# Will this change to a Trainium2 kernel pass its check?

The kernel runs 3 model parts in a row (gptneo, yuan, nllbd) on the 8 cores of one Trainium2 chip. It is written with Tile and Bass and kept as a source tree under src/, which a build step joins into one file. The check builds it, runs it in the instruction-level simulator with the race detector on, and compares the outputs with a reference. The source before the change passes.

## The change

~~~diff
--- a/src/common/exchange.py
+++ b/src/common/exchange.py
@@ -3,7 +3,7 @@
 SLOTS = ["sent"]
 ARRIVED = 16
 LANDING = ["g_got", "y0", "y_mix", "n_got", "n_mixes", "n_parts"]
-FIRST_ARRIVED = 3 * 16 + 4 * 8
+FIRST_ARRIVED = 1 + 3 * 16 + 4 * 8
 def opened(core, slots):
     return core.tc.collective(replica_groups=[list(range(8))], sems=len(slots), shared_outs=[core.mem[n] for n in LANDING])
 def gather(core, out, own, arrived, sent):
@@ -23,7 +23,7 @@
         if rank:
             pool.remote_dma(out[:, rank], own, sem[name + "_first"], sem[name + "_left"], to.pnc, to.rid, mask)
         else:
-            pool.tensor_copy(out[:, 0], own)
+            pool.tensor_copy(out[:, 0], own).then_inc(sem[name + "_first"], 1)
 def settle(core, name):
     pool, sem = core.nc.gpsimd, core.sem
     for rank, mask, _ in arms(core):
--- a/src/common/memory.py
+++ b/src/common/memory.py
@@ -2,11 +2,12 @@
 from src.common.types import F32, U8
 class Memory:
     def __init__(self, nc):
-        self.nc, self.placed = nc, {}
+        self.nc, self.placed, self.named = nc, {}, set()
         slab = nc.alloc_sbuf_tensor("arena", [128, TOP], U8)
         self.base = nc.lookup_mls(slab).memorylocations[0].addr
         self.banks = [nc.alloc_psum_tensor(f"bank{i}", [128, 512], F32) for i in range(8)]
     def __getitem__(self, name):
+        self.named.add(name)
         if name not in self.placed:
             if name in SBUF:
                 at, shape, dtype = SBUF[name]
@@ -14,6 +15,9 @@
             else:
                 self.placed[name] = self.in_bank(*PSUM[name])
         return self.placed[name]
+    def whole(self, name):
+        self.named.add(name)
+        return self.banks[PSUM[name][0]][:]
     def in_bank(self, bank, shape, dtype):
         flat = self.banks[bank][:]
         flat = flat if dtype == F32 else flat.bitcast(dtype)
@@ -23,4 +27,8 @@
         dims = "abc"[: len(shape)]
         sizes = dict(zip(dims, shape))
         return flat[:, :n].rearrange(f"p ({' '.join(dims)}) -> p {' '.join(dims)}", **sizes)
+    def touched(self):
+        names = sorted(self.named)
+        banks = {PSUM[n][0] for n in names if n in PSUM}
+        return [self.placed[n] for n in names if n in SBUF] + [self.banks[b][:] for b in sorted(banks)]
 
--- a/src/common/warm.py
+++ b/src/common/warm.py
@@ -1,8 +1,6 @@
-from src.common.arena import PSUM
-from src.common.types import F32
 def run(core, n, bank, data):
     pe, mem = core.nc.tensor, core.mem
-    out = mem.in_bank(PSUM[bank][0], (512,), F32)
+    out = mem.whole(bank)
     for _ in range(n):
         pe.matmul(out, mem["ident"], data, start=True, stop=True)
 
--- a/src/main.py
+++ b/src/main.py
@@ -22,8 +22,12 @@
             schedule.run(core)
         with tc.tile_critical(name="decode", sync_engine=EngineType.Pool):
             schedule.decode(core)
-        with tc.tile_critical(name="finish", sync_engine=EngineType.Pool):
+        done = {}
+        mem.named.clear()
+        with tc.tile_critical(name="finish", sync_engine=EngineType.Pool, done=done):
             schedule.finish(core)
+            nc.gpsimd.nop().then_inc(core.sem["n_end"], 1)
+            done[core.sem["n_end"], 1] = mem.touched()
         tc.no_sync_barrier()
     nc.sync.dma_start(outs[0][:, :], mem["y0"].rearrange("p r f -> p (r f)"))
     for c in range(2):
--- a/src/nllbd/plan.py
+++ b/src/nllbd/plan.py
@@ -3,7 +3,7 @@
 from src.yuan.plan import NEXT, SOURCES
 SEMS = ["n_gb", "n_rows", "n_rowa", "n_rowv", "n_mem", "n_meme", "n_pay", "n_payt", "n_paye", "n_payc", "n_stat", "n_u", "n_post"]
 SEMS += ["n_flip", "n_flipe", "n_sc", "n_max", "n_exp", "n_prob", "n_pt", "n_pte", "n_ptv", "n_mix", "n_mixe", "n_x", "n_xc", "n_xs"]
-SEMS += ["n_ht", "n_hida", "n_hidv", "n_dn", "n_dna", "n_dnv", "n_y2", "n_y2e", "n_clear", "n_y1_left", "n_y2_left"]
+SEMS += ["n_ht", "n_hida", "n_hidv", "n_dn", "n_dna", "n_dnv", "n_y2", "n_y2e", "n_end", "n_clear", "n_y1_left", "n_y2_left"]
 SLOTS = [f"n_pay_{s}" for s in SITES] + ["n_mix_a", "n_mix_c", "n_parts"]
 REMOTE = ["n_y1_first", "n_y2_first"]
 MEM, W_CK, W_CV = (SOURCES + i for i in range(3))
~~~

## Review

How does src/main.py arrange the critical sections, the barrier and the output DMAs after the finish section?

~~~text
$ cat -n src/main.py | sed -n '1,60p'
1	from concourse.mybir import EngineType
2	from src import schedule
3	from src.common import exchange
4	from src.common.core import Core
5	ALL = ("core_a", "core_b", "hbm")
6	def input_shard_spec():
7	    cols, rows, vec = (None, ALL), (ALL, None), (ALL,)
8	    spec = {"gptneo_w_up": cols, "gptneo_b_up": vec, "gptneo_b_down": vec, "gptneo_w_down": rows}
9	    spec |= {f"yuan_w_{n}": cols for n in "qkv"}
10	    spec |= {f"yuan_{n}_past": (None, ALL, None, None) for n in "kv"}
11	    for n in ("q", "k", "v", "o", "cq", "ck", "cv", "co", "up", "down"):
12	        spec[f"nllbd_w_{n}"] = rows if n == "down" else cols
13	        spec[f"nllbd_b_{n}"] = vec
14	    return spec
15	def tile_stack_gptneo_yuan_nllbd_kernel(tc, ins, outs):
16	    nc = tc.nc
17	    core = Core(tc, ins, schedule.SEMS, schedule.REMOTE)
18	    mem = core.mem
19	    with exchange.opened(core, schedule.SLOTS) as cc:
20	        core.open(cc, schedule.SLOTS)
21	        with tc.tile_critical(name="layers"):
22	            schedule.run(core)
23	        with tc.tile_critical(name="decode", sync_engine=EngineType.Pool):
24	            schedule.decode(core)
25	        with tc.tile_critical(name="finish", sync_engine=EngineType.Pool):
26	            schedule.finish(core)
27	        tc.no_sync_barrier()
28	    nc.sync.dma_start(outs[0][:, :], mem["y0"].rearrange("p r f -> p (r f)"))
29	    for c in range(2):
30	        half = outs[1][:, 1024 * c : 1024 * c + 1024].rearrange("p (r f) -> p r f", r=8)
31	        nc.sync.dma_start(half, mem["y1"][:, :, 128 * c : 128 * c + 128])
32	    nc.scalar.dma_start(outs[2][:, :], mem["y2"].rearrange("p r f -> p (r f)"))
~~~

src/main.py lines 25 to 32 show the finish section, a no_sync_barrier and then three groups of output DMAs on sync and scalar reading y0, y1 and y2. Where does src/ name FIRST_ARRIVED, the _first semaphores, gather, settle and the clear semaphore?

~~~text
$ grep -rnE 'FIRST_ARRIVED|_first|_left|exchange\.|n_clear|gather\(|settle\(|ARRIVED' src
src/main.py:19:    with exchange.opened(core, schedule.SLOTS) as cc:
src/gptneo/reduce.py:2:from src.common.exchange import ARRIVED, gather, scatter
src/gptneo/reduce.py:16:    pe.wait_ge(sem["g_parts"], ARRIVED)
src/gptneo/reduce.py:21:    gather(core, mem["y0"], mem["y0_own"], "g_y0_all", "sent")
src/nllbd/norm.py:2:from src.common.exchange import ARRIVED, gather
src/nllbd/norm.py:22:        pool.wait_ge(sem["n_clear"], 2)
src/nllbd/norm.py:23:    gather(core, mem["n_got"].bitcast(F32), pay.bitcast(F32), f"n_pay_{SITES[i]}", "sent")
src/nllbd/norm.py:30:    dve.wait_ge(sem[f"n_pay_{site}"], ARRIVED)
src/nllbd/norm.py:32:    pe.wait_ge(sem[f"n_pay_{site}"], ARRIVED)
src/nllbd/reduce.py:2:from src.common.exchange import ARRIVED, settle, to_first
src/nllbd/reduce.py:14:    pe.wait_ge(sem["n_parts"], ARRIVED)
src/nllbd/reduce.py:19:    to_first(core, mem["y2"], mem["n_y2_own"], "n_y2")
src/nllbd/reduce.py:20:    settle(core, "n_y2")
src/nllbd/reduce.py:26:        pool.memset(mem[name].bitcast(F32), 0.0).then_inc(sem["n_clear"], 1)
src/nllbd/plan.py:1:from src.common.exchange import ARRIVED
src/nllbd/plan.py:6:SEMS += ["n_ht", "n_hida", "n_hidv", "n_dn", "n_dna", "n_dnv", "n_y2", "n_y2e", "n_clear", "n_y1_left", "n_y2_left"]
src/nllbd/plan.py:8:REMOTE = ["n_y1_first", "n_y2_first"]
src/nllbd/plan.py:20:    return loads + [(core.mem["n_w_cq"], rows(core, "cq"), [("y_mixes", ARRIVED)])]
src/nllbd/plan.py:22:    return [(core.mem["n_w_" + n], rows(core, n), [(f"n_pay_{site}", ARRIVED)]) for n in {"a": ("o", "up"), "c": ("co", "down")}[site]]
src/nllbd/attend.py:46:    gather(core, mem["n_mixes"], mem["n_mix_own"], ("n_mix_a", "n_mix_c")[i], "sent")
src/nllbd/residual.py:2:from src.common.exchange import ARRIVED
src/nllbd/residual.py:16:    pe.wait_ge(sem[("n_mix_a", "n_mix_c")[i]], ARRIVED)
src/schedule.py:12:SLOTS = exchange.SLOTS + gptneo.SLOTS + yuan.SLOTS + nllbd.SLOTS
src/schedule.py:87:    exchange.settle(core, "n_y1")
src/common/exchange.py:4:ARRIVED = 16
src/common/exchange.py:6:FIRST_ARRIVED = 3 * 16 + 4 * 8
src/common/exchange.py:9:def gather(core, out, own, arrived, sent):
src/common/exchange.py:20:def to_first(core, out, own, name):
src/common/exchange.py:24:            pool.remote_dma(out[:, rank], own, sem[name + "_first"], sem[name + "_left"], to.pnc, to.rid, mask)
src/common/exchange.py:27:def settle(core, name):
src/common/exchange.py:30:        pool.wait_ge(sem[name + ("_left" if rank else "_first")], mask.bit_count() if rank else FIRST_ARRIVED)
src/yuan/output.py:3:from src.common.exchange import ARRIVED, to_first
src/yuan/output.py:8:    pool.wait_ge(sem["g_y0_all"], ARRIVED)
src/yuan/output.py:22:    pe.wait_ge(sem["y_mixes"], ARRIVED)
src/yuan/output.py:28:    to_first(core, core.mem["y1"], core.mem["y1_own"], "n_y1")
src/yuan/values.py:29:    gather(core, core.mem["y_mix"].rearrange("p r h b -> p r (h b)"), own, "y_mixes", "sent")
src/yuan/project.py:2:from src.common.exchange import ARRIVED
src/yuan/project.py:13:    pe.wait_ge(sem["g_y0_all"], ARRIVED)
src/yuan/project.py:15:    act.wait_ge(sem["g_y0_all"], ARRIVED)
~~~

FIRST_ARRIVED is used at src/common/exchange.py line 30 alone in src/; settle is called at src/schedule.py line 87 and src/nllbd/reduce.py line 20. Which calls make up run and decode?

~~~text
$ cat -n src/schedule.py | sed -n '1,80p'
1	from src.common import consts, exchange, stream, vectors, warm
2	from src.gptneo import down, norm, reduce, up
3	from src.gptneo import plan as gptneo
4	from src.nllbd import attend, ffn, prepare, queries, residual, sources
5	from src.nllbd import norm as norms
6	from src.nllbd import plan as nllbd
7	from src.nllbd import reduce as total
8	from src.yuan import keys, output, project, rotary, scores, softmax, values
9	from src.yuan import plan as yuan
10	SEMS = consts.NAMES + stream.RING_NAMES + vectors.NAMES + gptneo.SEMS + yuan.SEMS + nllbd.SEMS
11	REMOTE = nllbd.REMOTE
12	SLOTS = exchange.SLOTS + gptneo.SLOTS + yuan.SLOTS + nllbd.SLOTS
13	def run(core):
14	    gptneo.load_input(core)
15	    vectors.load(core)
16	    mem, sync = core.mem, core.nc.sync
17	    stream.issue(core, sync, gptneo.stream(core), gptneo.UP)
18	    stream.issue(core, sync, yuan.stream(core, sync.partition_id(), nllbd.sources(core), nllbd.projections(core)), gptneo.END)
19	    consts.build(core)
20	    norm.run(core)
21	    pid = core.nc.gpsimd.partition_id()
22	    gptneo.own_input(core, pid)
23	    vectors.own_gains(core, pid)
24	    consts.build_late(core)
25	    up.run(core)
26	    vectors.spread_turns(core)
27	    down.run(core)
28	    reduce.send_parts(core)
29	    keys.transpose(core, range(0, 8))
30	    reduce.run(core)
31	    output.residual(core, pid)
32	    keys.transpose(core, range(8, 16))
33	    warm.run(core, 16, "y_sc0", mem["y_k0"][:, 0, :])
34	    project.run(core)
35	    rotary.turn(core)
36	    rotary.flip(core)
37	    prepare.columns(core)
38	    for n in range(16, 32):
39	        scores.cached(core, 0, [2 * n - 32, 2 * n - 31])
40	        keys.transpose(core, [n])
41	    scores.new(core)
42	    rotary.expand(core, 1)
43	    softmax.run(core, 0)
44	    scores.cached(core, 1, range(16))
45	    softmax.new_value(core, 0)
46	    sources.flip(core)
47	    scores.cached(core, 1, range(16, 32))
48	    sources.keys(core)
49	    values.run(core, 0, range(2))
50	    softmax.run(core, 1)
51	    values.close(core, 0)
52	    softmax.new_value(core, 1)
53	    values.run(core, 1, range(3))
54	    values.close(core, 1)
55	    values.send(core)
56	    prepare.rows(core, 0)
57	    warm.run(core, 5, "warm", core.mem["y_v1"][:, 0, :])
58	    output.run(core, 0)
59	    norms.send(core, 0, core.mem["y1_own"][:, 0:128], core.mem["y1_own"][:, 0:128])
60	def decode(core):
61	    mem = core.mem
62	    w = mem["n_w_qkv"].rearrange("p r n -> p (r n)")[:, 0:512]
63	    stream.issue(core, core.nc.scalar, nllbd.late(core, "a"), nllbd.W_O)
64	    warm.run(core, 8, "n_rowp", w)
65	    norms.project(core, 0)
66	    total.clear(core)
67	    queries.run(core, 0)
68	    attend.run(core, 0)
69	    prepare.rows(core, 1)
70	    output.run(core, 1)
71	    warm.run(core, 4, "n_pt0", w)
72	    residual.add(core, 0)
73	    norms.send(core, 1, mem["n_x"], mem["n_x_bf"])
74	    residual.keep(core, 0)
75	    stream.issue(core, core.nc.scalar, nllbd.late(core, "c"), nllbd.W_CO)
76	    sources.values(core)
77	    warm.run(core, 4, "n_pt0", w)
78	    norms.project(core, 1)
79	    output.send(core)
80	    queries.run(core, 1)
~~~

settle is called at src/nllbd/reduce.py line 20, after to_first at line 19. What engine work and waits surround these two calls?

~~~text
$ cat -n src/nllbd/reduce.py | sed -n '1,40p'
1	from src.common import products
2	from src.common.exchange import ARRIVED, settle, to_first
3	from src.common.types import F32
4	from src.common.vectors import WIDTHS, first
5	def run(core):
6	    nc, mem, sem = core.nc, core.mem, core.sem
7	    pe, dve, pool = nc.tensor, nc.vector, nc.gpsimd
8	    acc, at = mem["n_y"], first(WIDTHS, "nllbd_b_down")
9	    pe.wait_ge(sem["n_xc"], 4)
10	    products.row(core, acc, mem["brow"][0:1, at : at + 128])
11	    products.add(core, acc, [mem["n_x_bf"]])
12	    pe.wait_ge(sem["n_x"], 2)
13	    products.add(core, acc, [mem["n_x_lo"]])
14	    pe.wait_ge(sem["n_parts"], ARRIVED)
15	    products.add(core, acc, [mem["n_parts"][:, r, :] for r in range(8)], stop=True).then_inc(sem["n_y2"], 1)
16	    dve.wait_ge(sem["n_y2"], 1)
17	    dve.tensor_copy(mem["n_y2_own"], acc).then_inc(sem["n_y2e"], 1)
18	    pool.wait_ge(sem["n_y2e"], 1)
19	    to_first(core, mem["y2"], mem["n_y2_own"], "n_y2")
20	    settle(core, "n_y2")
21	    pool.wait_ge(sem["sent"], 144)
22	def clear(core):
23	    pool, mem, sem = core.nc.gpsimd, core.mem, core.sem
24	    pool.wait_ge(sem["y_out"], 1)
25	    for name in ("y1", "y2"):
26	        pool.memset(mem[name].bitcast(F32), 0.0).then_inc(sem["n_clear"], 1)
~~~

The change passes done= to tc.tile_critical. Hazards so far: the counts on n_y1_first and n_y2_first with a local rise added, the outputs missed by done, aliasing of named tiles, and the exit of engines other than Pool. Which pages of docs/ speak of tile_critical or done=?

~~~text
$ grep -rnE 'done=|tile_critical|no_sync_barrier' docs
(library or docs, not printed)
~~~

In src/schedule.py output.send stands at line 79 and the settle call at line 87. What does finish run, in what order?

~~~text
$ cat -n src/schedule.py | sed -n '79,110p'
79	    output.send(core)
80	    queries.run(core, 1)
81	    attend.run(core, 1)
82	    prepare.rows(core, 2)
83	    warm.run(core, 2, "warm", w)
84	    residual.add(core, 1)
85	    norms.send(core, 2, mem["n_x"], mem["n_x_bf"])
86	    residual.keep(core, 1)
87	    exchange.settle(core, "n_y1")
88	def finish(core):
89	    w = core.mem["n_w_qkv"].rearrange("p r n -> p (r n)")[:, 0:512]
90	    warm.run(core, 8, "warm", w)
91	    norms.project(core, 2)
92	    ffn.run(core)
93	    warm.run(core, 9, "n_rowp", w)
94	    total.run(core)
~~~

docs/trainium-docs/programming-models/02-tile.md speaks of critical sections and done= at lines 118 to 182. Which rules does that section set for done=, left-out tensors and the exit?

~~~text
$ cat -n docs/trainium-docs/programming-models/02-tile.md | sed -n '116,182p'
(library or docs, not printed)
~~~

finish, at src/schedule.py lines 88 to 94, runs warm, norms.project, ffn and total.run. norms.project and norms.send lie in src/nllbd/norm.py. Which engines and tiles do they use?

~~~text
$ cat -n src/nllbd/norm.py | sed -n '1,70p'
1	from src.common import products
2	from src.common.exchange import ARRIVED, gather
3	from src.common.norm import aggregate
4	from src.common.types import ACT, ALU, F32
5	from src.nllbd.config import BEFORE, COL, EPS, PIECES, POSTS, SITES, US, WIDTH
6	def send(core, i, x, x_bf):
7	    nc, mem, sem = core.nc, core.mem, core.sem
8	    pe, act, dve, pool = nc.tensor, nc.scalar, nc.vector, nc.gpsimd
9	    pay = mem["n_pay"]
10	    for eng in (pe, dve):
11	        eng.wait_ge(*((sem["y_y1"], 1) if i == 0 else (sem["n_xc"], 2 * i - (eng is pe))))
12	    for eng in (act, dve):
13	        eng.wait_ge(sem["sent"], 16 * BEFORE[i])
14	    pe.transpose(mem["n_payp"], x_bf, mem["ident"]).then_inc(sem["n_payt"], 1)
15	    act.wait_ge(sem["gown"], 1)
16	    act.wait_ge(sem["n_payt"], i + 1)
17	    act.activation(pay[:, 0:128], mem["n_payp"], ACT.Copy, scale=mem["gown"][:, i : i + 1]).then_inc(sem["n_paye"], 1)
18	    dve.bn_stats(pay.bitcast(F32)[:, 64:70], x).then_inc(sem["n_pay"], 1)
19	    pool.wait_ge(sem["n_paye"], i + 1)
20	    pool.wait_ge(sem["n_pay"], i + 1)
21	    if i == 1:
22	        pool.wait_ge(sem["n_clear"], 2)
23	    gather(core, mem["n_got"].bitcast(F32), pay.bitcast(F32), f"n_pay_{SITES[i]}", "sent")
24	def project(core, i):
25	    nc, mem, sem = core.nc, core.mem, core.sem
26	    pe, dve = nc.tensor, nc.vector
27	    site = SITES[i]
28	    got, small, u, z = mem["n_got"], mem["small"], (mem["n_u0"], mem["n_u1"]), mem["n_z"]
29	    w, rows = mem[("n_w_qkv", "n_w_cq", "n_w_up")[i]], mem["n_rows"][:, :, COL[site] : COL[site] + WIDTH[site]]
30	    dve.wait_ge(sem[f"n_pay_{site}"], ARRIVED)
31	    aggregate(core, got.bitcast(F32)[:, :, 64:70], small[:, 16:18], EPS, small[:, 18:20], "n_stat", 3 * i)
32	    pe.wait_ge(sem[f"n_pay_{site}"], ARRIVED)
33	    dve.wait_ge(sem["n_rowa"], i + 1)
34	    dve.wait_ge(sem["n_rowv"], i + 1)
35	    for j, (a, b) in enumerate(PIECES[i]):
36	        at = POSTS[i] + 2 * j
37	        products.chain(core, u[j][:, : b - a], [(got[:, r, 0:128], w[:, r, a:b]) for r in range(8)]).then_inc(sem["n_u"], 1)
38	        dve.wait_ge(sem["n_u"], US[i] + j + 1)
39	        dve.scalar_tensor_tensor(z[:, a:b], rows[:, 0, a:b], small[:, 16:17], u[j][:, : b - a], ALU.mult, ALU.subtract, reverse1=True).then_inc(sem["n_post"], 1)
40	        dve.wait_ge(sem["n_post"], at + 1)
41	        dve.wait_ge(sem["n_stat"], 3 * i + 3)
42	        dve.scalar_tensor_tensor(mem["n_out"][:, a:b], z[:, a:b], small[:, 19:20], rows[:, 1, a:b], ALU.mult, ALU.add).then_inc(sem["n_post"], 1)
~~~

finish runs ffn.run before total.run. Which tiles, engines and semaphores does the ffn code use?

~~~text
$ cat -n src/nllbd/ffn.py | sed -n '1,60p'
1	from src.common.exchange import scatter
2	from src.common.stream import RING, RING_NAMES
3	from src.common.types import ACT, ALU
4	from src.nllbd.plan import W_DOWN
5	def run(core):
6	    nc, mem, sem = core.nc, core.mem, core.sem
7	    pe, act, dve, pool = nc.tensor, nc.scalar, nc.vector, nc.gpsimd
8	    for c in range(2):
9	        pe.wait_ge(sem["n_post"], 8 + 2 * c)
10	        for m in range(2):
11	            block = mem["n_out"][:, 256 * c + 128 * m : 256 * c + 128 * m + 128]
12	            x = pe.transpose(mem[f"n_htp{c}"][:, m, :], block, mem["ident"])
13	        x.then_inc(sem["n_ht"], 1)
14	    act.wait_ge(sem["n_ht"], 1)
15	    act.activation(mem["n_hidT"][:, 0:2, :], mem["n_htp0"], ACT.Relu).then_inc(sem["n_hida"], 1)
16	    dve.wait_ge(sem["n_ht"], 2)
17	    dve.tensor_scalar(mem["n_hidT"][:, 2:4, :], mem["n_htp1"], 0.0, None, ALU.max).then_inc(sem["n_hidv"], 1)
18	    pe.wait_ge(sem[RING_NAMES[W_DOWN % RING]], 16 * (W_DOWN // RING + 1))
19	    for m in range(4):
20	        pe.wait_ge(sem["n_hida" if m < 2 else "n_hidv"], 1)
21	        for n in range(2):
22	            x = pe.matmul(mem[f"n_dn{n}"], mem["n_hidT"][:, m, :], mem["n_w_down"][:, m, 512 * n : 512 * n + 512], start=m == 0, stop=m == 3)
23	            if m == 3:
24	                x.then_inc(sem["n_dn"], 1)
25	    part = mem["n_part"].rearrange("p s f -> p (s f)")
26	    act.wait_ge(sem["n_dn"], 1)
27	    act.copy(part[:, 0:512], mem["n_dn0"]).then_inc(sem["n_dna"], 1)
28	    dve.wait_ge(sem["n_dn"], 2)
29	    dve.tensor_copy(part[:, 512:1024], mem["n_dn1"]).then_inc(sem["n_dnv"], 1)
30	    pool.wait_ge(sem["n_dna"], 1)
31	    pool.wait_ge(sem["n_dnv"], 1)
32	    scatter(core, mem["n_parts"], mem["n_part"], "n_parts", "sent")
~~~

The change adds n_end to SEMS and named to the memory object. How does Memory place tiles before the change?

~~~text
$ cat -n src/common/memory.py | sed -n '1,40p'
1	from src.common.arena import PSUM, SBUF, TOP
2	from src.common.types import F32, U8
3	class Memory:
4	    def __init__(self, nc):
5	        self.nc, self.placed = nc, {}
6	        slab = nc.alloc_sbuf_tensor("arena", [128, TOP], U8)
7	        self.base = nc.lookup_mls(slab).memorylocations[0].addr
8	        self.banks = [nc.alloc_psum_tensor(f"bank{i}", [128, 512], F32) for i in range(8)]
9	    def __getitem__(self, name):
10	        if name not in self.placed:
11	            if name in SBUF:
12	                at, shape, dtype = SBUF[name]
13	                self.placed[name] = self.nc.alloc_sbuf_tensor_at(name, [128, *shape], dtype, offset=self.base + at)[:]
14	            else:
15	                self.placed[name] = self.in_bank(*PSUM[name])
16	        return self.placed[name]
17	    def in_bank(self, bank, shape, dtype):
18	        flat = self.banks[bank][:]
19	        flat = flat if dtype == F32 else flat.bitcast(dtype)
20	        n = 1
21	        for d in shape:
22	            n *= d
23	        dims = "abc"[: len(shape)]
24	        sizes = dict(zip(dims, shape))
25	        return flat[:, :n].rearrange(f"p ({' '.join(dims)}) -> p {' '.join(dims)}", **sizes)
~~~

The section on critical sections says that the compile is refused if done= lists memory other than a tile whose bytes overlap those of a pool, or those of a tensor to which it is no alias; src/common/memory.py line 6 places the slab named arena under every tensor of line 13. The hazards are that refusal, a local rise on a fresh semaphore, and a missing drain. Where do the docs treat alloc_sbuf_tensor_at and aliases?

~~~text
$ grep -rnE 'alloc_sbuf_tensor_at|not its alias|fresh=|fresh semaphore' docs
(library or docs, not printed)
~~~

The grep in docs/ pointed to 02-tile.md at line 323, on aliases inside an otherwise unused tensor. What does that line say in full?

~~~text
$ cat -n docs/trainium-docs/programming-models/02-tile.md | sed -n '317,334p'
(library or docs, not printed)
~~~

Line 323 of 02-tile.md names, as one of two ways, aliases inside an nc.sbuf_tensor that has no other use and stays open for the whole context; src/common/memory.py lines 6 and 13 place the tensors in a slab from nc.alloc_sbuf_tensor. Does the changed kernel pass, with the collective's exit and the treatment of mixed increments still open?

## Verdict

1. The change gives finish done= with n_end instead of drains, and adds a local increment to each _first semaphore.
2. Count: the wait becomes 1 + 3 * 16 + 4 * 8 = 81. The old total of 80 plus the copy's 1 meets it, so no subset passes. y1 and y2 have separate semaphores.
3. Drains formerly covered the copy and the engines' last work. Now Pool reaches the nop after settle, which covers the copy on rank 0 and _left elsewhere, and after sent reaches 144 (src/nllbd/reduce.py lines 20, 21).
4. ACT ends with n_dna, DVE with n_y2e, PE with n_y2; these reach Pool through ffn.py line 30 and reduce.py lines 16 to 18. Earlier work on each engine stands ahead of these.
5. touched() lists y2, the other named SBUF tensors and whole PSUM banks; warm names its bank through whole(). The y2 DMA therefore waits for n_end. The y0 and y1 writes lie in the earlier sections, which still drain; finish names neither tensor.
6. The SBUF tensors lie inside the arena slab, of which src/common/memory.py takes only the address, close to the layout that 02-tile.md line 323 names, so the shared-bytes refusal likely does not fire.
7. Open: the exit of the collective and the detector's treatment of local and remote increments on one semaphore. The kernel likely passes.

Forecast: passes.

## The check

~~~text
tile_stack_gptneo_yuan_nllbd.py: 40 modules, 1181 lines
Relative error of output 0 in the simulator: 2.730e-03
Relative error of output 1 in the simulator: 3.998e-03
Relative error of output 2 in the simulator: 6.328e-03
1 passed
~~~

## What the pass rests on

The kernel passed, which leaves open which order carries the change. The last lines read on Pool are the copy into y2, settle, the wait on sent and the n_end nop. Without drains, is the copy ordered before the output DMA by its own increment on n_y2_first, or by something else?

The increment of 1 on the tensor_copy in to_first, and the 1 in FIRST_ARRIVED, make Pool on the first core wait until its own copy into y2[:, 0] is complete before the nop raises n_end. Without both, settle waits for the 80 remote increments alone. The nop writes nothing and may complete before the copy, so the scalar DMA of y2, released by n_end, should read bytes of a copy that nothing orders before it: a data race on y2.

~~~diff
--- a/src/common/exchange.py
+++ b/src/common/exchange.py
@@ -3,7 +3,7 @@
 SLOTS = ["sent"]
 ARRIVED = 16
 LANDING = ["g_got", "y0", "y_mix", "n_got", "n_mixes", "n_parts"]
-FIRST_ARRIVED = 1 + 3 * 16 + 4 * 8
+FIRST_ARRIVED = 3 * 16 + 4 * 8
 def opened(core, slots):
     return core.tc.collective(replica_groups=[list(range(8))], sems=len(slots), shared_outs=[core.mem[n] for n in LANDING])
 def gather(core, out, own, arrived, sent):
@@ -23,7 +23,7 @@
         if rank:
             pool.remote_dma(out[:, rank], own, sem[name + "_first"], sem[name + "_left"], to.pnc, to.rid, mask)
         else:
-            pool.tensor_copy(out[:, 0], own).then_inc(sem[name + "_first"], 1)
+            pool.tensor_copy(out[:, 0], own)
 def settle(core, name):
     pool, sem = core.nc.gpsimd, core.sem
     for rank, mask, _ in arms(core):
~~~

The build should succeed and the race detector likely stops the run with a RaceCondition on y2 on worker 1, between the Pool tensor_copy of src/common/exchange.py and the output DMA of y2 on the scalar queue.

~~~text
tile_stack_gptneo_yuan_nllbd.py: 40 modules, 1181 lines
E   concourse.bass_interp.WorkerRaceCondition: Worker process crashed during simulation: 1 (exit code 1)
E   Worker 1 raised bass_rust.RaceCondition: Single-core race (core 0)
E   READ(timed_kernel/y2_1667) without proper synchronization with prior op WRITE(timed_kernel/y2_1667) which is Pool instruction #34, but this READ is only synchronized with Pool instructions through #33. The current op is SDMA packets on HWDGE queue of Activation (qActDynamicHW) engines 0,1,2,3,4,5,6,7,8,9,10,11,12,13,14,15 (#27 on engine 0).
E   Prior Instruction I-4149 :  PL TensorCopy out=[dt.bfloat16@timed_kernel/y2_1667_set:[[1024, 128], [1, 128]]] in=[dt.bfloat16@timed_kernel/n_y2_own_4136_set:[[128, 128], [1, 128]]]  layer=timed_kernel
E   Current Instruction I-6198 : ACT DMACopy wait:S[n_end]>=1 out=[dt.bfloat16@out_2_set:[[1024, 128], [1, 1024]]] in=[dt.bfloat16@timed_kernel/y2_1667_set:[[1024, 128], [1, 1024]]] queue=qActDynamicHW mode=Copy oob_is_err=True cce_op=AluOpType.bypass single_packet=False ant_dge_precooked=True  update:S[DMAHW1_88]+=16 layer=timed_kernel
E   Prior WRITE AP: PhysicalAccessPattern(ap=[[1024, 128], [1, 128]], offset=0, dtype=dt.bfloat16, dynamic_ap_info=None, memref='timed_kernel/y2_1667', memsetref='timed_kernel/y2_1667_set', shape_register=None, bass_ap=None)
E   Current READ AP: PhysicalAccessPattern(ap=[[1024, 128], [1, 1024]], offset=0, dtype=dt.bfloat16, dynamic_ap_info=None, memref='timed_kernel/y2_1667', memsetref='timed_kernel/y2_1667_set', shape_register=None, bass_ap=None)
E   Shadow view of prior WRITE:283
E   Shadow view of current READ:1748
E   Prior Instruction Traceback:
E     File "test_sim_stack_gptneo_yuan_nllbd.py", line 1161, in test_tile_stack_gptneo_yuan_nllbd
E       _rtest()
E     File "test_sim_stack_gptneo_yuan_nllbd.py", line 867, in test_tile_stack_gptneo_yuan_nllbd
E       _ret = tile_stack_gptneo_yuan_nllbd_kernel(tc, ins, outs)
E     File "src/main.py:28, in tile_stack_gptneo_yuan_nllbd_kernel
E       schedule__finish(core)
E     File "src/schedule.py:94, in schedule__finish
E       nllbd_reduce__run(core)
E     File "src/nllbd/reduce.py:19, in nllbd_reduce__run
E       common_exchange__to_first(core, mem["y2"], mem["n_y2_own"], "n_y2")
E     File "src/common/exchange.py:26, in common_exchange__to_first
E       pool.tensor_copy(out[:, 0], own)
E   Current Instruction Traceback:
E     File "test_sim_stack_gptneo_yuan_nllbd.py", line 1161, in test_tile_stack_gptneo_yuan_nllbd
E       _rtest()
E     File "test_sim_stack_gptneo_yuan_nllbd.py", line 867, in test_tile_stack_gptneo_yuan_nllbd
E       _ret = tile_stack_gptneo_yuan_nllbd_kernel(tc, ins, outs)
E     File "src/main.py:36, in tile_stack_gptneo_yuan_nllbd_kernel
E       nc.scalar.dma_start(outs[2][:, :], mem["y2"].rearrange("p r f -> p (r f)"))
E   caused by RuntimeError: in instruction I-6198: OpDebugInfo(OpDebugInfoData { op_name: None, tensorizer_id: None, filename: Some("tile_stack_gptneo_yuan_nllbd.py"), lineno: Some(1181), bass_funcname: Some("tile_stack_gptneo_yuan_nllbd_kernel"), kernel_name: Some("test_tile_stack_gptneo_yuan_nllbd:timed_kernel"), 
1 failed
~~~

## Why

In src/common/exchange.py the Pool tensor_copy into y2[:, 0] raises n_y2_first by 1, and settle waits on the first core for 81: that 1 plus the former 80. The nop raising n_end follows on Pool, and the scalar queue's DMA of y2 waits for n_end. This version passed. With the copy's increment and the 1 in FIRST_ARRIVED both removed, worker 1 raised RaceCondition: the DMA waited for n_end >= 1, yet was synchronized with Pool only through #33, while the copy was #34. That run does not test either part alone. In these runs the y2 read held where finish had no done=, or had it with the copy's own increment waited for before n_end, and failed where finish had done= without that increment and its count.

Read before the verdict: src/main.py:1-60, src/schedule.py:1-80, src/nllbd/reduce.py:1-40, src/schedule.py:79-110, docs/trainium-docs/programming-models/02-tile.md:116-182, src/nllbd/norm.py:1-70, src/nllbd/ffn.py:1-60, src/common/memory.py:1-40, docs/trainium-docs/programming-models/02-tile.md:317-334.
